# Will this change to a Trainium2 kernel pass its check?

The kernel runs 3 model parts in a row (f5, fnetb, gmlpl) on the 8 cores of one Trainium2 chip. It is written with Tile and Bass and kept as a source tree under src/, which a build step joins into one file. The check builds it, runs it in the instruction-level simulator with the race detector on, and compares the outputs with a reference. The source before the change passes.

## The change

~~~diff
--- a/src/fnetb/config.py
+++ b/src/fnetb/config.py
@@ -9,7 +9,7 @@
 for _s in range(2):
     SHARDS |= {f"fnetb_w_m{_s}up": (None, EIGHT), f"fnetb_b_m{_s}up": (EIGHT,), f"fnetb_w_m{_s}down": (EIGHT, None)}
 COS_D = Blocks("cd", 6, D, 3, "f5_out", "fn1_mix")
-SIN_D = Blocks("sd", 6, D, 3, "f5_out", "fn1_mix")
+SIN_D = Blocks("sd", 6, D, 3, ["f5_out", "f5_ffn"], "fn1_mix")
 WUP = [Blocks(f"wup{s}", 6, MINE, 6, ("fn0_mix", "fn0_rest")[s], ("f5_early", "gm_mix")[s]) for s in range(2)]
 WDOWN = [Blocks(f"wdown{s}", 3, D, 3, ("fn0_mix", "fn1_mix")[s], ("f5_early", "gm_mix")[s]) for s in range(2)]
 WEIGHTS = [COS_D, SIN_D, *WUP, *WDOWN]
--- a/src/fnetb/layer.py
+++ b/src/fnetb/layer.py
@@ -4,7 +4,7 @@
 NORM_ROWS = {f"{kind}{norm}{sub}": f"fnetb_{kind}_{norm}{sub}" for sub in range(2) for norm in "ab" for kind in "gb"}
 LOADS = [
     C.COS_D.some("fnetb_cos_d", (0,)), C.SIN_D.some("fnetb_sin_d", (0,)), ("f5_out", "ct_rows", tables.load_token_rows),
-    C.COS_D.some("fnetb_cos_d", (1,)), C.SIN_D.some("fnetb_sin_d", (1,)),
+    C.COS_D.some("fnetb_cos_d", (1,)), C.SIN_D.some("fnetb_sin_d", (1,), "fn0_mix"),
     *C.WUP[0].entries("fnetb_w_m0up"), *C.WDOWN[0].entries("fnetb_w_m0down"),
     *C.WUP[1].entries("fnetb_w_m1up"),
 ]
@@ -28,7 +28,7 @@
     meanwhile[1]()
     return (lambda s: got[s // 2][:, s % 2, :], list(got.values()), (env.x_next, 64, C.D)), lambda: [run_to_end(stage) for stage in (one, two)]
 def last(env, ex, g, x1, banks):
-    return ffn.run(env, ex, 1, g, x1, banks, aside=g == 0, keep_warm=g, before=2 * g, wait=g)
+    return ffn.run(env, ex, 1, g, x1, banks, aside=g == 0, keep_warm=5 * g, before=2 * g, wait=g)
 def end(stage):
     run_to_end(stage)
 def store_set(env, ex, g):
--- a/src/gmlpl/config.py
+++ b/src/gmlpl/config.py
@@ -6,14 +6,14 @@
 EPS = 1e-5
 SHARDS = {"gmlpl_g_s0": (EIGHT,), "gmlpl_b_s0": (EIGHT,), "gmlpl_w_out0": (EIGHT, None)}
 WSIDE = Blocks("wside", 8, MINE, 8, "fn1_mix", "fn1_ffn")
-WGATE = Blocks("wgate", 8, MINE, 8, "fn1_early", "gm_in")
-WOUT = Blocks("wout", 3, D, 3, "gm_in", "gm_out")
+WGATE = Blocks("wgate", 8, MINE, 8, "fn1_ffn", "gm_in")
+WOUT = Blocks("wout", 3, D, 3, "fn1_ffn", "gm_out")
 WEIGHTS = [WSIDE, WGATE, WOUT]
 BUFFERS = {"h_all": ([128, 2, INPUT], BF), "side_got": ([96, 128], F32), **{f"gm_gotq{q}": ([128, D], BF) for q in range(2)}, "out_all": ([128, 2, D], BF)}
 PLAN = [
     ("wpos", 1024, "f5_mod", "gm_mix"), ("wposT", 1024, "f5_ffn", "gm_out"), ("bpos", 512, "f5_mod", "gm_mix"),
     ("gm_gain", 32, "fn0_ffn", "gm_in"), ("gm_bias", 32, "fn0_ffn", "gm_in"), ("side_b", 1536, "fn1_ffn", "gm_in"),
-    ("gate_b", 32, "gm_in", "gm_mix"), ("wside_m", 4608, "fn1_ffn", "gm_in"), ("wgate_m", 4608, "fn1_early", "gm_mix"), ("g_s", 768, "fn1_ffn", "gm_mix"),
+    ("gate_b", 32, "gm_in", "gm_mix"), ("wside_m", 4608, "fn1_ffn", "gm_in"), ("wgate_m", 4608, "fn1_ffn", "gm_mix"), ("g_s", 768, "fn1_ffn", "gm_mix"),
     ("b_s", 768, "fn1_ffn", "gm_mix"), ("h_mine", 384, "fn1_ffn", "gm_in"),
     ("h_all", 3072, "fn1_mix", "gm_in"), ("gm_xT", 3072, "gm_in", "gm_in"), ("side", 1536, "gm_in", "gm_mix"),
     ("side_st", 64, "gm_in", "gm_mix"), ("side_row", 512, "gm_in", "gm_mix"), ("side_eps", 32, "gm_in", "gm_mix"), ("side_got", 512, "fn1_mix", "gm_mix"),
--- a/src/gmlpl/enter.py
+++ b/src/gmlpl/enter.py
@@ -13,7 +13,7 @@
             left, right, lo, size = terms[g][i]
             env.nc.tensor.matmul(ps[32 * g:32 * g + 32, lo:lo + size], left, right, start=True, stop=True)
     warm(env, 2)
-    norm = norms.Norm(env, "ln_in", 4, 256, C.EPS, 1, 1)
+    norm = norms.Norm(env, "ln_in", 4, 256, C.EPS, 1, 3)
     norm.measure(ps[:, 0:256])
     norm.root()
     h = env.sb("h_mine", [128, 192])
--- a/src/gmlpl/layer.py
+++ b/src/gmlpl/layer.py
@@ -5,15 +5,13 @@
 NORM_ROWS = {"g_in": "gmlpl_g_a0", "b_in": "gmlpl_b_a0", "g_s": "gmlpl_g_s0", "b_s": "gmlpl_b_s0"}
 EARLY_LOADS = [("f5_mod", "gm_pos", tables.load_token_weights)]
 LOADS = [("fn1_mix", "gm_side", lambda env: tables.input_weights(env, C.WSIDE, "bside", C.WIDE)),
-         ("fn1_early", "gm_gate", lambda env: tables.input_weights(env, C.WGATE, "bgate", 0)), ("gm_in", "gm_out", tables.output_weights)]
+         ("fn1_early", "gm_gate", lambda env: tables.input_weights(env, C.WGATE, "bgate", 0)), ("fn1_early", "gm_out", tables.output_weights)]
 def run(env, ex, y1, aside):
     w = env.w
     folded = w["folded"]
     enter.run(env, ex, y1)
     b = split.Split(env, "gm", 6, (2, 3, 4, 1))
-    begun = spatial.begin(env, b, folded.rows)
-    yield
-    every = ex.land("h_all", first=True)
+    begun, every = spatial.begin(env, b, folded.rows), ex.land("h_all", first=True)
     yield
     side, row = spatial.side_columns(env, b, begun, every, folded.w["side"], aside)
     ex.send("side_got", row[:], "R s t -> S (R s) t")
@@ -27,6 +25,7 @@
     yield
     env.enter("gm_mix")
     norm, mixed = spatial.run(env, side, got, *w["pos"], w["g_s"], w["b_s"])
+    yield
     got = leave.send(env, ex, norm, mixed, w["pos"][0], gateT, w["gm_out"][0])
     yield
     leave.finish(env, ex, got, w["gm_out"][1], y1)
--- a/src/schedule.py
+++ b/src/schedule.py
@@ -65,12 +65,12 @@
     next(cold)
     folded.join("gate", w["gm_gate"][0])
     folded.gate_bias(*w["gm_gate"], 6)
-    next(gm)
     f5.send_rest(ex, late, early)
     next(gm)
     next(cold)
     next(gm)
     f5.store_rest(env, ex)
+    next(gm)
     next(hot, None)
     next(cold, None)
     next(gm)
~~~

## Review

The diff moves one next(gm) in src/schedule.py from before f5.send_rest to after f5.store_rest, and src/gmlpl/layer.py loses one yield and gains another. Which steps of gm, hot and cold stand around lines 65 to 76, and in what order are the phases of the buffers entered before them?

~~~text
$ cat -n src/schedule.py | sed -n '1,80p'
1	from src.common import consts
2	from src.common.arena import Arena
3	from src.common.env import Env
4	from src.common.exchange import round_of
5	from src.common.order import run as run_to_end
6	from src.common.stream import Stream
7	from src.common.warm import warm
8	from src.f5 import config as f5_config, layer as f5
9	from src.fnetb import config as fnetb_config, layer as fnetb, mixing, tables as fnetb_tables
10	from src.gmlpl import config as gmlpl_config, layer as gmlpl, tables as gmlpl_tables
11	STAGES = ["start", "x0", "x1", "f5_mod", "f5_front", "f5_qkv", "f5_att", "f5_sent", "f5_out", "f5_norm", "f5_ffn",
12	          "fn0_mix", "fn0_ffn", "fn0_rest", "f5_early", "fn1_mix", "fn1_ffn", "fn1_early", "gm_in", "gm_mix", "gm_out", "end"]
13	LIMIT = 212800
14	def run(tc, ins, outs):
15	    plan = consts.PLAN + f5_config.PLAN + fnetb_config.PLAN + gmlpl_config.PLAN
16	    with tc.sbuf_pool(name="sbuf", bufs=1) as sbuf, tc.psum_pool(name="psum", bufs=1) as psum:
17	        env = Env(tc, ins, outs, Arena(sbuf, psum, plan, STAGES, LIMIT))
18	        env.stream = Stream(env)
19	        biases, norms = {**f5.BIASES, **fnetb.BIASES, **gmlpl.BIASES}, {**fnetb.NORM_ROWS, **gmlpl.NORM_ROWS}
20	        rows = [("f5_mod", name, lambda env, n=name: env.stream.row(n, env.ins[biases[n]])) for name in biases]
21	        rows += [("f5_qkv", f"row_{name}", lambda env, n=name: env.stream.row(n, env.ins[norms[n]])) for name in norms]
22	        late = [("f5_front", "late consts", lambda env: env.consts.late(env))]
23	        env.loads = f5.HEAD + f5.loads(rows, gmlpl.EARLY_LOADS) + late + fnetb.LOADS + gmlpl.LOADS + fnetb.LAST_LOADS
24	        with tc.manual_schedule():
25	            with round_of(env, {**f5_config.BUFFERS, **fnetb_config.FIRST_BUFFERS}) as ex:
26	                env.consts = consts.Consts(env, lambda: env.enter("start"))
27	                env.enter("x0")
28	                every, late, early = f5.run(env, ex)
29	                fillers = (lambda: (next(early), fnetb_tables.affine(env, 0, "b", (4, 0)), warm(env, 3),
30	                                    fnetb_tables.affine(env, 1, "a", (2, 3)), warm(env, 3)), lambda: env.enter("f5_early"))
31	                slot = lambda s: every[s // 2][:, s % 2, :]
32	                warm(env, 4, 3)
33	                begun = mixing.begin(env, 0, slot, every[1])
34	                x, complete = fnetb.first(env, ex, slot, [every[1], every[0]], (late, 64, 512), begun, fillers)
35	                early = run_to_end(early)
36	                begun, landed = mixing.begin(env, 1, x[0], x[1][0]), ex.landed["x1_all0"]
37	                complete()
38	                warm(env, 4)
39	            with round_of(env, {**f5_config.REST_BUFFERS, **fnetb_config.LAST_BUFFERS, **gmlpl_config.BUFFERS}) as ex:
40	                fnetb.resume(env, landed, "fn1_mix")
41	                tail(env, ex, mixing.run(env, 1, *x, begun), every, late, early)
42	def tail(env, ex, x1, every, late, early):
43	    env.enter("fn1_ffn")
44	    folded, w = gmlpl_tables.Folded(env, 1), env.w
45	    w["folded"] = folded
46	    hot, cold = fnetb.last(env, ex, 1, x1, (0, 1, 2, 3, 4)), fnetb.last(env, ex, 0, x1, (5, 6, 0, 1, 5))
47	    next(hot)
48	    next(cold)
49	    fnetb.resume(env, ex.landed["m1_all0"], "fn1_early")
50	    warm(env, 4)
51	    fnetb_tables.affine(env, 1, "b", (3, 4))
52	    gmlpl_tables.norms(env, (5, 6))
53	    folded.scale("side", w["gm_side"][0])
54	    folded.join("side", w["gm_side"][0])
55	    folded.side_bias(*w["gm_side"], 3)
56	    warm(env, 5)
57	    next(hot)
58	    next(cold)
59	    fnetb.resume(env, ex.landed["m1_got1q1"], "gm_in")
60	    f5.store_late(env, every)
61	    folded.scale("gate", w["gm_gate"][0], by_act=True)
62	    y1 = next(hot)
63	    gm = gmlpl.run(env, ex, y1, cold)
64	    next(gm)
65	    next(cold)
66	    folded.join("gate", w["gm_gate"][0])
67	    folded.gate_bias(*w["gm_gate"], 6)
68	    next(gm)
69	    f5.send_rest(ex, late, early)
70	    next(gm)
71	    next(cold)
72	    next(gm)
73	    f5.store_rest(env, ex)
74	    next(hot, None)
75	    next(cold, None)
76	    next(gm)
77	    for g in (1, 0):
78	        fnetb.store_set(env, ex, g)
79	    warm(env, 14)
80	    next(gm, None)
~~~

Lines 63 to 80 show five next(gm) before the last one and cold passed into gmlpl.run as aside; phases fn1_early and gm_in enter through fnetb.resume at lines 49 and 59. Which statements of src/gmlpl/layer.py fall between its yields, before and after the diff?

~~~text
$ cat -n src/gmlpl/layer.py | sed -n '1,45p'
1	from src.common import split
2	from src.common.section import Section
3	from src.gmlpl import config as C, enter, leave, spatial, tables
4	BIASES = {"bout": "gmlpl_b_out0"}
5	NORM_ROWS = {"g_in": "gmlpl_g_a0", "b_in": "gmlpl_b_a0", "g_s": "gmlpl_g_s0", "b_s": "gmlpl_b_s0"}
6	EARLY_LOADS = [("f5_mod", "gm_pos", tables.load_token_weights)]
7	LOADS = [("fn1_mix", "gm_side", lambda env: tables.input_weights(env, C.WSIDE, "bside", C.WIDE)),
8	         ("fn1_early", "gm_gate", lambda env: tables.input_weights(env, C.WGATE, "bgate", 0)), ("gm_in", "gm_out", tables.output_weights)]
9	def run(env, ex, y1, aside):
10	    w = env.w
11	    folded = w["folded"]
12	    enter.run(env, ex, y1)
13	    b = split.Split(env, "gm", 6, (2, 3, 4, 1))
14	    begun = spatial.begin(env, b, folded.rows)
15	    yield
16	    every = ex.land("h_all", first=True)
17	    yield
18	    side, row = spatial.side_columns(env, b, begun, every, folded.w["side"], aside)
19	    ex.send("side_got", row[:], "R s t -> S (R s) t")
20	    yield
21	    gateT = env.sb("gateT", [128, 3, 256])
22	    b.open_banks(3)
23	    wgate = folded.w["gate"]
24	    with Section(env, "gate", [b.xT, gateT, wgate, folded.columns]) as s:
25	        b.inner(s, gateT, lambda k, col, width: wgate[:, k, col:col + width], 6, folded.columns, [])
26	    got = ex.land("side_got", first=True)
27	    yield
28	    env.enter("gm_mix")
29	    norm, mixed = spatial.run(env, side, got, *w["pos"], w["g_s"], w["b_s"])
30	    got = leave.send(env, ex, norm, mixed, w["pos"][0], gateT, w["gm_out"][0])
31	    yield
32	    leave.finish(env, ex, got, w["gm_out"][1], y1)
~~~

Lines 63 to 80 of src/schedule.py show the order of the steps, and the diff's configs give WOUT, WGATE and SIN_D new phases. Where are the class Blocks and the arena defined in src?

~~~text
$ grep -rnE 'Blocks|class Arena|def (some|entries|enter|resume|load|plan|place|free|ready|take)\b|env\.loads|keep_warm' src
src/gmlpl/config.py:4:from src.common.stream import Blocks
src/gmlpl/config.py:8:WSIDE = Blocks("wside", 8, MINE, 8, "fn1_mix", "fn1_ffn")
src/gmlpl/config.py:9:WGATE = Blocks("wgate", 8, MINE, 8, "fn1_early", "gm_in")
src/gmlpl/config.py:10:WOUT = Blocks("wout", 3, D, 3, "gm_in", "gm_out")
src/schedule.py:23:        env.loads = f5.HEAD + f5.loads(rows, gmlpl.EARLY_LOADS) + late + fnetb.LOADS + gmlpl.LOADS + fnetb.LAST_LOADS
src/common/section.py:1:from src.common.stream import Blocks, Row
src/common/section.py:34:        elif isinstance(used, Blocks):
src/common/section.py:54:    def ready(self, token, *tiles):
src/common/section.py:55:        tiles = [t for tile in tiles for t in (tile.tiles if isinstance(tile, Blocks) else [tile])]
src/common/arena.py:41:class Arena:
src/common/stream.py:21:    def load(self, tile, pieces, engine=None, run=None):
src/common/stream.py:50:class Blocks:
src/common/stream.py:56:    def plan(self):
src/common/stream.py:58:    def entries(self, key, engine=None):
src/common/stream.py:61:    def some(self, key, tiles, stage=None):
src/common/stream.py:63:    def load(self, env, src, stage=None, engine=None, tiles=None):
src/common/env.py:14:    def enter(self, stage):
src/common/ffn.py:86:def plan(tag, width, hidden, first, last):
src/common/norms.py:4:    def __init__(self, env, tag, groups, width, eps, bank=None, keep_warm=0, before=0):
src/common/norms.py:6:        self.before, self.behind = before, keep_warm
src/common/norms.py:44:def plan(tag, groups, first, last):
src/fnetb/mixing.py:40:    norm = norms.Norm(env, f"ln_a{sub}", 2, C.W, C.EPS, keep_warm=6)
src/fnetb/config.py:4:from src.common.stream import Blocks
src/fnetb/config.py:11:COS_D = Blocks("cd", 6, D, 3, "f5_out", "fn1_mix")
src/fnetb/config.py:12:SIN_D = Blocks("sd", 6, D, 3, "f5_out", "fn1_mix")
src/fnetb/config.py:13:WUP = [Blocks(f"wup{s}", 6, MINE, 6, ("fn0_mix", "fn0_rest")[s], ("f5_early", "gm_mix")[s]) for s in range(2)]
src/fnetb/config.py:14:WDOWN = [Blocks(f"wdown{s}", 3, D, 3, ("fn0_mix", "fn1_mix")[s], ("f5_early", "gm_mix")[s]) for s in range(2)]
src/fnetb/layer.py:12:def resume(env, landed, stage):
src/fnetb/layer.py:20:    one, two = ffn.run(env, ex, 0, 1, x1, (0, 3, 2, 1, 4), keep_warm=7, before=2), ffn.run(env, ex, 0, 0, x1, (5, 6, 0, 1, 5), keep_warm=3, before=2)
src/fnetb/layer.py:31:    return ffn.run(env, ex, 1, g, x1, banks, aside=g == 0, keep_warm=g, before=2 * g, wait=g)
src/fnetb/ffn.py:5:def run(env, ex, sub, g, x1, banks, aside=False, keep_warm=0, before=0, wait=0):
src/fnetb/ffn.py:22:    norm = norms.Norm(env, f"ln_b{sub}{g}", 4, W, C.EPS, None if aside else banks[1], keep_warm, before)
src/build.py:158:def load(name):
src/build.py:181:    def place(name):
src/f5/config.py:4:from src.common.stream import Blocks
src/f5/config.py:20:WO = Blocks("wo", 8, D, 4, "f5_mod", "f5_ffn")
src/f5/config.py:21:WUP = Blocks("wup", 8, HID, 1, "f5_mod", "f5_early")
src/f5/config.py:22:WDOWN = Blocks("wdown", 16, D, 4, "f5_front", "f5_early")
src/f5/front.py:5:def load(env, *tiles):
src/f5/rope.py:4:def load(env):
(43 lines in all)
~~~

The grep places Blocks at src/common/stream.py:50 with plan at 56, entries at 58 and some at 61; the bytes' owner, Arena, is at src/common/arena.py:41. What do the phases of Blocks, a list of first phases as in SIN_D, and the stage argument of some turn into?

~~~text
$ cat -n src/common/stream.py | sed -n '1,80p'
1	from concourse import mybir
2	from src.common.env import F32
3	RING = 14
4	RUN = 2048
5	SHORT = 512
6	BIAS_ROWS = {
7	    "bout": ("bias", 0, 0, 1024),
8	    "bo": ("bias", 0, 1024, 1024), "bup": ("bias", 32, 0, 2048),
9	    "bdown": ("bias", 32, 2048, 1024), "bup0": ("bias", 0, 2048, 384), "bup1": ("bias", 0, 2432, 384),
10	    "bdown0": ("bias", 64, 0, 768), "bdown1": ("bias", 64, 768, 768),
11	    "bside": ("bias_gm", 0, 0, 384), "bgate": ("bias_gm", 0, 384, 384),
12	    **{f"{kind}{sub}": ("norms", 32 * sub, 768 * i, 768) for sub in range(2) for i, kind in enumerate(("ga", "ba", "gb", "bb"))},
13	    "g_in": ("norms", 64, 0, 1024), "b_in": ("norms", 64, 1024, 1024), "g_s": ("norms", 64, 2048, 384), "b_s": ("norms", 64, 2432, 384),
14	}
15	BIAS_BYTES = {"bias": 6144, "bias_gm": 1536, "norms": 6144}
16	class Stream:
17	    def __init__(self, env):
18	        self.env = env
19	        self.sems = [env.tc.alloc_semaphore(f"stream{i}") for i in range(RING)]
20	        self.n, self.gate = 0, None
21	    def load(self, tile, pieces, engine=None, run=None):
22	        if engine is self.env.nc.gpsimd:
23	            for dst, src in pieces:
24	                engine.dma_start(dst, src)
25	            return
26	        sem, gate, self.gate = self.sems[self.n % RING], self.gate, None
27	        self.n += 1
28	        with self.env.tc.tile_critical(name=f"load{self.n}", done={(sem, 16 * len(pieces)): [tile[:]]}) as section:
29	            if gate is not None:
30	                info = mybir.DependencyInfo(mybir.DependencyClass.Sync, mybir.DependencyReason.DATA)
31	                self.env.tc.add_manual_dep(section, gate.ins.name, info, reason="the exchange has the DMA engines first")
32	            for dst, src in pieces:
33	                (engine or self.env.nc.sync).dma_start(dst, src, max_dma_last_dim=run).then_inc(sem, 16)
34	    def hold(self, ins):
35	        self.gate = ins
36	    def row(self, name, src):
37	        tile_name, line, at, width = BIAS_ROWS[name]
38	        tile = self.env.bias[tile_name]
39	        view = tile[line:line + 1, at:at + width]
40	        engine = self.env.nc.gpsimd if tile_name == "norms" else self.env.nc.sync
41	        engine.dma_start(view, src.rearrange("(a n) -> a n", a=1))
42	        return Row(tile, view, self.env.consts.ones[line:line + 1, :])
43	class Row:
44	    def __init__(self, tile, view, ones):
45	        self.tile, self.view, self._ones = tile, view, ones
46	    def __call__(self, col, width):
47	        return self.view[:, col:col + width]
48	    def ones(self, n):
49	        return self._ones[:, 0:n]
50	class Blocks:
51	    def __init__(self, name, n_k, width, step, first, last):
52	        self.name, self.n_k, self.width, self.step, self.last = name, n_k, width, step, last
53	        n = n_k // step
54	        self.first = [first] * n if isinstance(first, str) else first
55	        self.tiles = [None] * n
56	    def plan(self):
57	        return [(f"{self.name}.{i}", 2 * self.step * self.width, first, self.last) for i, first in enumerate(self.first)]
58	    def entries(self, key, engine=None):
59	        stages = list(dict.fromkeys(self.first))
60	        return [(stage, self.name, lambda env, stage=stage: self.load(env, env.ins[key], stage, engine)) for stage in stages]
61	    def some(self, key, tiles, stage=None):
62	        return stage or self.first[tiles[0]], self.name, lambda env: self.load(env, env.ins[key], tiles=tiles)
63	    def load(self, env, src, stage=None, engine=None, tiles=None):
64	        for i, first in enumerate(self.first):
65	            if i in tiles if tiles else stage in (None, first):
66	                lo, tile = 128 * self.step * i, env.sb(f"{self.name}.{i}", [128, self.step, self.width])
67	                rows = src[lo:lo + 128 * self.step, :].rearrange("(k p) n -> p k n", p=128)
68	                view = tile[:]
69	                if self.step == 1:
70	                    view, rows = tile[:, 0, :], rows[:, 0, :]
71	                env.stream.load(tile, [(view, rows)], engine and getattr(env.nc, engine), RUN if 2 * self.width > RUN else None)
72	                self.tiles[i] = tile
73	        return self
74	    def __call__(self, k, col, width):
75	        return self.tiles[k // self.step][:, k % self.step, col:col + width]
76	def spread_row(env, name, row, groups, bank):
77	    width = row.view.shape[1] // groups
78	    t, ps, n = env.sb(name, [128, width]), env.ps(f"{name}_ps", bank), 128 // groups
79	    for g in range(groups):
80	        env.nc.tensor.matmul(ps[n * g:n * g + n, 0:width], row.ones(n), row(width * g, width), start=True, stop=True)
~~~

The grep places Arena at src/common/arena.py:41 in the same list that names Blocks.plan at src/common/stream.py:56. How does it pick an offset from first and last phase, and what happens when the placed bytes exceed LIMIT?

~~~text
$ cat -n src/common/arena.py | sed -n '1,80p'
1	import random
2	from concourse import mybir
3	ALIGN = 32
4	BANK = 2048
5	SEEDS = 60
6	def haste(placed, at, size, a, b):
7	    cost = 0
8	    for lo, hi, x, y in placed:
9	        if lo < at + size and at < hi:
10	            gap = a - y if y < a else x - b
11	            cost += {1: 8, 2: 3, 3: 1}.get(gap, 0)
12	    return cost
13	def fit(plan, stages, order, limit):
14	    placed, out, total = [], {}, 0
15	    for i in order:
16	        name, size, first, last = plan[i]
17	        a, b = stages.index(first), stages.index(last)
18	        size, at = -(-size // ALIGN) * ALIGN, 0
19	        for lo, hi, x, y in sorted(placed):
20	            if x <= b and a <= y and lo < at + size and at < hi:
21	                at = hi
22	        if at + size > limit:
23	            return None
24	        total += haste(placed, at, size, a, b)
25	        placed.append((at, at + size, a, b))
26	        out[name] = at
27	    return total, out
28	def solve(plan, stages, limit):
29	    assert len({e[0] for e in plan}) == len(plan), "two entries share a name"
30	    assert all(stages.index(a) <= stages.index(b) for _, _, a, b in plan), "an entry ends before it starts"
31	    fits = []
32	    for seed in range(SEEDS):
33	        rnd = random.Random(seed)
34	        weight = [e[1] * (1 + (0.5 * rnd.random() if seed else 0)) for e in plan]
35	        fits.append(fit(plan, stages, sorted(range(len(plan)), key=lambda i: -weight[i]), limit))
36	    fits = [f for f in fits if f]
37	    assert fits, f"no fit within {limit}; bytes per stage: {peaks(plan, stages)}"
38	    return min(fits, key=lambda f: f[0])[1]
39	def peaks(plan, stages):
40	    return {s: sum(size for _, size, a, b in plan if stages.index(a) <= i <= stages.index(b)) for i, s in enumerate(stages)}
41	class Arena:
42	    def __init__(self, sbuf, psum, plan, stages, limit):
43	        self.sbuf, self.psum = sbuf, psum
44	        self.offsets = solve(plan, stages, limit)
45	        self.sizes = {name: size for name, size, _, _ in plan}
46	    def tile(self, name, shape, dtype):
47	        words = 1
48	        for n in shape[1:]:
49	            words *= n
50	        size = words * mybir.dt.size(dtype)
51	        assert size <= self.sizes[name], f"{name}: {size} bytes, {self.sizes[name]} planned"
52	        return self.sbuf.tile(shape, dtype, name=name, offset=self.offsets[name])
53	    def bank(self, name, first, shape=(128, 512), dtype=mybir.dt.float32):
54	        return self.psum.tile(list(shape), dtype, name=name, offset=first * BANK)
~~~

Blocks.plan lists one range per tile and a late load stays inside it; Arena shares bytes only between disjoint phases and asserts on no fit. Hazards named: bytes at fn1_ffn (SBUF limit); tiles ending in gm_in used after the earlier gm_mix; banks of hot or cold against Split banks 2, 3, 4, 1 and spatial; stream ring counts; land order; warm banks. Which banks and yields has fnetb.last (src/schedule.py:46)?

~~~text
$ cat -n src/fnetb/ffn.py | sed -n '1,60p'
1	from src.common import norms, packed, split
2	from src.common.warm import warm
3	from src.fnetb import config as C
4	W = C.D // 4
5	def run(env, ex, sub, g, x1, banks, aside=False, keep_warm=0, before=0, wait=0):
6	    nc, w = env.nc, env.w
7	    tag = f"fn{sub}{g}"
8	    every = ex.gather_packed(f"m{sub}_all{g}", x1, 64, C.W, (g,))
9	    yield
10	    block = split.block_in_steps if aside else split.block
11	    parts = yield from block(env, tag, every, w[f"wup{sub}"], w[f"bup_c{sub}"], w[f"wdown{sub}"], C.D, banks[0:4])
12	    got = ex.scatter_parts(f"m{sub}_got{g}", parts)
13	    yield
14	    warm(env, wait)
15	    ps = env.ps(f"{tag}_down", banks[4])
16	    own = lambda c: packed.picks(env.consts.ident, x1, 64, C.W, range(32 * g, 32 * g + 32), W * c, W)
17	    if aside:
18	        yield ps, [*got, w[f"bdown{sub}"], x1, "fold", "ident"]
19	    mm = split.fold(env, ps, got, C.D, w[f"bdown{sub}"], own)
20	    if aside:
21	        yield mm
22	    norm = norms.Norm(env, f"ln_b{sub}{g}", 4, W, C.EPS, None if aside else banks[1], keep_warm, before)
23	    norm.measure(ps[:, 0:W])
24	    norm.root()
25	    out = env.sb(f"{tag}_out", [128, W])
26	    norm.apply(ps[:, 0:W], w[f"gb{sub}"][:], w[f"bb{sub}"][:], env.fp(f"{tag}_tmp", [128, W])[:], out[:])
27	    if sub == 0:
28	        yield ex.gather_packed(f"x1_all{g}", out, 32, W)
29	        for c in range(4):
30	            nc.scalar.copy(env.x_next[32 * g:32 * g + 32, W * c:W * c + W], out[32 * c:32 * c + 32, :])
31	    else:
32	        yield out
33	        ex.gather_packed(f"y1_all{g}", out, 32, W)
34	def store(env, ex, g):
35	    (env.nc.sync if g else env.nc.scalar).dma_start(env.outs[1][256 * g:256 * g + 256, :].rearrange("(p q) c -> p q c", q=2), ex[f"y1_all{g}"][:])
~~~

Lines 46 and 74 to 76 with lines 31 to 33 show fn10_out and fn11_out gathered after their norm; gm_mix and spatial.run now come before those gathers. The Split yields themselves are not shown here. Up to which phases are fn10_out, the ln_b tiles and the other tiles of src/fnetb/config.py planned?

~~~text
$ cat -n src/fnetb/config.py | sed -n '1,45p'
1	from src.common import norms
2	from src.common.cores import EIGHT
3	from src.common.env import BF
4	from src.common.stream import Blocks
5	T, D, HID, MINE = 512, 768, 3072, 384
6	EPS = 1e-6
7	ROWS, G, W = 64, 2, 384
8	SHARDS = {}
9	for _s in range(2):
10	    SHARDS |= {f"fnetb_w_m{_s}up": (None, EIGHT), f"fnetb_b_m{_s}up": (EIGHT,), f"fnetb_w_m{_s}down": (EIGHT, None)}
11	COS_D = Blocks("cd", 6, D, 3, "f5_out", "fn1_mix")
12	SIN_D = Blocks("sd", 6, D, 3, "f5_out", "fn1_mix")
13	WUP = [Blocks(f"wup{s}", 6, MINE, 6, ("fn0_mix", "fn0_rest")[s], ("f5_early", "gm_mix")[s]) for s in range(2)]
14	WDOWN = [Blocks(f"wdown{s}", 3, D, 3, ("fn0_mix", "fn1_mix")[s], ("f5_early", "gm_mix")[s]) for s in range(2)]
15	WEIGHTS = [COS_D, SIN_D, *WUP, *WDOWN]
16	GATHERED = [128, 2, D], BF
17	FIRST_BUFFERS = {f"{name}{g}": GATHERED for g in (1, 0) for name in ("m0_all", "x1_all")}
18	LAST_BUFFERS = {f"{name}{g}": GATHERED for g in (1, 0) for name in ("m1_all", "y1_all")}
19	FIRST_BUFFERS |= {f"m0_got{g}q{q}": ([128, D], BF) for g in (1, 0) for q in range(2)}
20	LAST_BUFFERS |= {f"m1_got{g}q{q}": ([128, D], BF) for g in (1, 0) for q in range(2)}
21	PLAN = [
22	    ("ct_rows", 1024, "f5_out", "f5_ffn"), ("st_rows", 1024, "f5_out", "f5_ffn"), ("ct", 1024, "f5_out", "fn1_mix"), ("table", 32, "f5_att", "f5_att"),
23	    ("bup_c0", 32, "f5_ffn", "f5_early"), ("bup_c1", 32, "f5_ffn", "gm_mix"),
24	    ("x_next", 1536, "fn0_ffn", "fn1_mix"),
25	]
26	for _s, _m, _end in ((0, "fn0_mix", "f5_early"), (1, "fn1_mix", "gm_mix")):
27	    PLAN += [(f"uT{_s}", 1536, ("f5_ffn", "f5_early")[_s], _m), (f"fn_tmp{_s}", 1536, _m, _m), (f"m_rows{_s}", 768, _m, _end), (f"m_out{_s}", 768, _m, _m)] + norms.plan(f"ln_a{_s}", G, _m, _m)
28	    PLAN += [(f"{_k}_a{_s}", 768, ("f5_ffn", "fn0_ffn")[_s], _m) for _k in "gb"] + [(f"{_k}_b{_s}", 384, ("fn0_ffn", "fn1_ffn")[_s], _end) for _k in "gb"]
29	    for _g in (1, 0):
30	        _a, _b = (("fn0_ffn", "f5_early"), ("fn1_ffn", "gm_mix" if _g == 0 else "fn1_ffn"))[_s]
31	        _first = "start" if _s == 0 else "fn1_mix"
32	        _t = f"fn{_s}{_g}"
33	        PLAN += [(f"m{_s}_all{_g}", 3072, _first, _b), *((f"m{_s}_got{_g}q{_q}", 1536, _first, _b) for _q in range(2)), (f"{_t}_xT", 3072, _a, _b),
34	                 (f"{_t}_hidT", 1536, _a, _b), *((f"{_t}_part{_q}", 1536, _a, _b) for _q in range(2)), (f"{_t}_tmp", 768, _a, _b)]
35	        PLAN += norms.plan(f"ln_b{_s}{_g}", 4, _a, _b)
36	for _g in range(2):
37	    PLAN += [(f"x1_all{_g}", 3072, "start", "fn1_mix"), (f"fn0{_g}_out", 384, "fn0_ffn", "f5_early"), (f"fn1{_g}_out", 384, "fn1_ffn", "end"), (f"y1_all{_g}", 3072, "fn1_mix", "end")]
38	for _w in WEIGHTS:
39	    PLAN += _w.plan()
~~~

Config lines 30 to 37 hold cold's tiles to gm_mix and fn10_out, fn11_out, y1_all to end, so gm_mix before lines 74 and 75 cuts no such range. What lies there was not shown. Still open: banks, loads, landings. Which banks and yields do the lines of src carry?

~~~text
$ grep -rnE 'env\.ps\(|open_banks|next\(aside|yield|enter\("(fn0_mix|gm_out|f5_ffn)|sin_d|"sd"|ex\.land\(' src
src/gmlpl/layer.py:15:    yield
src/gmlpl/layer.py:16:    every = ex.land("h_all", first=True)
src/gmlpl/layer.py:17:    yield
src/gmlpl/layer.py:20:    yield
src/gmlpl/layer.py:22:    b.open_banks(3)
src/gmlpl/layer.py:26:    got = ex.land("side_got", first=True)
src/gmlpl/layer.py:27:    yield
src/gmlpl/layer.py:31:    yield
src/gmlpl/tables.py:21:    ps = env.ps("wpos_ps", 6, (128, 2, 2, 128), BF)
src/gmlpl/tables.py:33:        self.env, self.nc, ps = env, env.nc, env.ps("gm_cols", bank, (128, 2, 8))
src/gmlpl/tables.py:54:        ps = self.env.ps("side_b_ps", bank, (1, C.MINE))
src/gmlpl/tables.py:62:        ps = self.env.ps("gate_b_ps", bank, (128, 3))
src/gmlpl/leave.py:8:    b.open_banks()
src/gmlpl/leave.py:13:    banks = [env.ps(f"y2_ps{i}", 3 + i) for i in range(2)]
src/gmlpl/enter.py:9:    ps = env.ps("in_ps", 0)
src/gmlpl/spatial.py:7:    b.open_banks()
src/gmlpl/spatial.py:20:    total, used = next(aside)
src/gmlpl/spatial.py:31:        s.ready(s.mark("pe", next(aside)), total)
src/gmlpl/spatial.py:41:    ps = env.ps("side_back", 6, (128, 2, 8, 6))
src/gmlpl/spatial.py:43:    mixed = [env.ps(f"mixed_ps{c}", 3 + c) for c in range(3)]
src/common/warm.py:4:        fill(env, n, env.ps("warm", bank))
src/common/split.py:11:    def open_banks(self, n=4):
src/common/split.py:12:        self.ps = [self.env.ps(f"{self.tag}_ps{i}", bank) for i, bank in enumerate(self.banks[:n])]
src/common/split.py:64:    b.open_banks()
src/common/split.py:67:    yield
src/common/split.py:68:    b.open_banks(3)
src/common/split.py:77:    b.open_banks()
src/common/split.py:82:    yield
src/common/stream.py:78:    t, ps, n = env.sb(name, [128, width]), env.ps(f"{name}_ps", bank), 128 // groups
src/common/stream.py:84:    t, ps = env.sb(name, [128, 3], F32), env.ps(f"{name}_ps", bank)
src/common/ffn.py:16:    def open_banks(self, up=True, down=True):
src/common/ffn.py:18:        self.t_ps = [env.ps(f"{tag}_t{i}", banks[i], (128, 4, 128), BF) for i in range(2)]
src/common/ffn.py:19:        self.up_ps = [env.ps(f"{tag}_u{i}", banks[2 + i]) for i in range(len(self.chunks))] if up else []
src/common/ffn.py:20:        self.down_ps = env.ps(f"{tag}_d", banks[5]) if down else None
src/common/ffn.py:70:        self.open_banks()
src/common/ffn.py:77:        self.open_banks(down=False)
src/common/ffn.py:78:        spare = self.env.ps("warm", BANK)
src/common/ffn.py:81:        yield
src/common/ffn.py:82:        self.open_banks(up=False)
src/common/ffn.py:83:        self.takers, spare = ("act", "act"), self.env.ps("warm", BANK)
(85 lines in all)
~~~

The grep shows spatial.begin opening all Split banks (2, 3, 4, 1) before cold's step, side_columns taking next(aside) twice, and banks 6 and 3 to 5 in the mixing part of spatial; its 40 lines did not reach the fn0_mix and sin_d parts. In src/common/split.py, what do lines 60 to 84 do between the yields, and which banks does block_in_steps open when?

~~~text
$ cat -n src/common/split.py | sed -n '8,87p'
8	        self.xT = env.sb(f"{tag}_xT", [128, n_blocks, 2, 128]) if n_blocks else None
9	        if n_blocks:
10	            claim(env, self.xT[0:1, n_blocks // 2, 0, 0:1], self.xT[0:1, 0, 0, 0:1])
11	    def open_banks(self, n=4):
12	        self.ps = [self.env.ps(f"{self.tag}_ps{i}", bank) for i, bank in enumerate(self.banks[:n])]
13	        self.free, self.used = [None] * n, 0
14	    def bank(self, s):
15	        i = self.held + self.used % (len(self.ps) - self.held)
16	        self.used += 1
17	        s.touch(self.ps[i])
18	        s.need("pe", self.free[i])
19	        return self.ps[i], i
20	    def turn(self, s, every):
21	        tokens, at = [], 0
22	        for part, engine in enumerate(("dve", "act", "dve")):
23	            n = -(-(self.n_blocks - at) // (3 - part))
24	            ps, i = self.bank(s)
25	            view = ps[:].bitcast(BF)[:, 0:n * 256].rearrange("p (k q t) -> p k q t", k=n, q=2)
26	            for k in range(n):
27	                for q in range(2):
28	                    lo = 128 * (at + k)
29	                    mm = self.nc.tensor.transpose(view[:, k, q, :], every[:, q, lo:lo + 128], self.env.consts.ident[:])
30	            s.need(engine, s.mark("pe", mm))
31	            copy = self.nc.scalar.copy if engine == "act" else self.nc.vector.tensor_copy
32	            self.free[i] = s.mark(engine, copy(self.xT[:, at:at + n], view))
33	            tokens.append(self.free[i])
34	            at += n
35	        return tokens
36	    def inner(self, s, out, w, n_k, bias, tokens):
37	        last = []
38	        for c in range(3):
39	            ps, i = self.bank(s)
40	            for k in range(n_k):
41	                if k % 2 == 0:
42	                    s.need("pe", tokens[min(3 * k // n_k, 2)] if tokens else None)
43	                mm = self.nc.tensor.matmul(ps[:, 0:T], w(k, 128 * c, 128), self.xT[:, k].rearrange("p q t -> p (q t)"), start=k == 0, stop=k == n_k - 1)
44	            s.need("act", s.mark("pe", mm))
45	            self.free[i] = s.mark("act", self.nc.scalar.activation(out[:, c, :], ps[:, 0:T], ACT.Gelu_apprx_tanh, bias=bias[:, c:c + 1]))
46	            last.append(self.free[i])
47	        return last
48	    def partial(self, s, parts, zT, w, width, tokens):
49	        half, tokens = width // 2, [None] * (3 - len(tokens)) + tokens
50	        for q in range(2):
51	            for n in range(2):
52	                ps, i = self.bank(s)
53	                for c in range(3):
54	                    s.need("pe", tokens[c])
55	                    mm = packed.full(self.nc, ps[:, 0:half], zT[:, c, 128 * q:128 * q + 128], w(c, half * n, half), c == 0, c == 2)
56	                engine = ("dve", "act")[n]
57	                s.need(engine, s.mark("pe", mm))
58	                copy = self.nc.scalar.copy if n else self.nc.vector.tensor_copy
59	                self.free[i] = s.mark(engine, copy(parts[q][:, half * n:half * n + half], ps[:, 0:half]))
60	                s.ready(self.free[i], parts[q])
61	def block_in_steps(env, tag, every, wup, bup, wdown, width, banks):
62	    b = Split(env, tag, 6, banks)
63	    hidT, parts = env.sb(f"{tag}_hidT", [128, 3, T]), parts_of(env, tag, width)
64	    b.open_banks()
65	    with Section(env, f"{tag}_0", [b.xT, hidT, every, wup, bup, "ident"]) as s:
66	        b.inner(s, hidT, wup, 6, bup, b.turn(s, every))
67	    yield
68	    b.open_banks(3)
69	    with Section(env, f"{tag}_1", [hidT, wdown]) as s:
70	        b.partial(s, parts, hidT, wdown, width, [None])
71	    return parts
72	def parts_of(env, tag, width):
73	    return [env.sb(f"{tag}_part{q}", [128, width]) for q in range(2)]
74	def block(env, tag, every, wup, bup, wdown, width, banks):
75	    b = Split(env, tag, 6, banks)
76	    hidT, parts = env.sb(f"{tag}_hidT", [128, 3, T]), parts_of(env, tag, width)
77	    b.open_banks()
78	    with Section(env, tag, [b.xT, hidT, every, wup, bup, wdown, "ident"]) as s:
79	        tokens = b.turn(s, every)
80	        b.partial(s, parts, hidT, wdown, width, b.inner(s, hidT, wup, 6, bup, tokens))
81	    return parts
82	    yield
83	def fold(env, ps, got, width, bias, extra):
84	    w = width // 4
85	    return packed.rows_by_weight(env.nc, ps, 4, w, w, lambda q: env.consts.fold[:, q, :], lambda q, col, size: got[q][:, col:col + size], 2, bias, extra)
~~~

Lines 61 to 71 show block_in_steps opening 5, 6, 0, 1 (src/schedule.py:58), then 5, 6, 0 (line 65); block yields nothing after hot's parts. Split gm sits in 2, 3, 4, 1 from the same first step as before. The diff moves ex.land of h_all ahead of cold's scatter: what does src/common/exchange.py wait on, and can another send raise that count?

~~~text
$ cat -n src/common/exchange.py | sed -n '1,80p'
1	from contextlib import contextmanager
2	from src.common.cores import ALL
3	class Round:
4	    def __init__(self, env, cc, buffers):
5	        self.env, self.cc, self.buffers = env, cc, buffers
6	        self.sems, self.sent, self.landed = dict(zip(buffers, cc.sems)), {}, {}
7	    def __getitem__(self, name):
8	        return self.buffers[name]
9	    def _send(self, name, transfers, how, sizes):
10	        self.sent[name] = sum(self.cc.remote_dma_broadcast_einops(out, in_, remote_sem=self.sems[name], sizes=sizes or None, **{how: pattern})
11	                  for out, in_, pattern in transfers)
12	    def land(self, name, first=False):
13	        buf = self.buffers[name]
14	        self.landed[name] = self.cc.wait_inc(self.sems[name], self.sent[name], acquire=[buf[:]], block_collective=first)
15	        return buf
16	    def send(self, name, in_, pattern, **sizes):
17	        self._send(name, [(self.buffers[name][:], in_, pattern)], "repeat", sizes)
18	    def gather(self, name, in_, pattern, **sizes):
19	        self.send(name, in_, pattern, **sizes)
20	        return self.land(name)
21	    def send_packed(self, name, tile, n, w, sets=(0,), lo=0):
22	        buf, moves = self.buffers[name], []
23	        hi = lo + buf.shape[2]
24	        for i, s in enumerate(sets):
25	            for piece in range(lo // w, -(-hi // w)):
26	                a, b, at = max(lo, w * piece), min(hi, w * piece + w), n * piece + 32 * s
27	                moves.append((buf[:, 2 * i:2 * i + 2, a - lo:b - lo], tile[at:at + 32, a - w * piece:b - w * piece], "R (p q) c -> S (R p) q c"))
28	        self._send(name, moves, "repeat", {"p": 16})
29	    def gather_packed(self, name, *args):
30	        self.send_packed(name, *args)
31	        return self.land(name)
32	    def scatter(self, name, in_):
33	        flat = lambda t: t.rearrange("p a b -> p (a b)") if len(t.shape) == 3 else t
34	        self._send(name, [(flat(self.buffers[name][:]), flat(in_), "R (S p) f -> S (R p) f")], "rearrange", {})
35	        return self.land(name)
36	    def scatter_parts(self, name, parts):
37	        return [self.scatter(f"{name}q{q}", part[:]) for q, part in enumerate(parts)]
38	@contextmanager
39	def round_of(env, shapes):
40	    buffers = {name: env.sb(name, *spec) for name, spec in shapes.items()}
41	    with env.tc.collective(replica_groups=ALL, shared_outs=[b[:] for b in buffers.values()], sems=len(buffers)) as cc:
42	        yield Round(env, cc, buffers)
~~~

Lines 6 to 14 give every buffer its own semaphore, so no other send reaches the h_all count; what block_collective blocks was not read and stays open. The diff also delays sd.1 to fn0_mix, while src/schedule.py:33 calls mixing.begin for sub 0. In src/fnetb/mixing.py, is that phase entered before the first read of the second sine block?

~~~text
$ cat -n src/fnetb/mixing.py | sed -n '1,60p'
1	from src.common import norms, packed
2	from src.common.section import Section, claim
3	from src.common.warm import warm
4	from src.fnetb import config as C
5	HALVES = ((0, 1, 2, 6, 7, 8), (3, 4, 5, 9, 10, 11))
6	def begin(env, sub, every, tile):
7	    ps, ct, uT = [env.ps(f"u_ps{sub}{i}", i, (128, 3, 128)) for i in range(2)], env.w["ct"], env.sb(f"uT{sub}", [128, 6, 128])
8	    claim(env, uT[0:1, 0, 0:1], uT[0:1, 3, 0:1])
9	    with Section(env, f"mixing{sub}_1", [*ps, ct, tile]) as s:
10	        for half in range(2):
11	            for j in range(3):
12	                f = 128 * (3 * half + j)
13	                for slot in (2, 3):
14	                    mm = env.nc.tensor.matmul(ps[half][:, j, :], every(slot)[:, f:f + 128], ct[:, slot].rearrange("p h i -> p (h i)"), start=j == 0 and slot == 2, stop=False)
15	        s.mark("pe", mm)
16	    return ps, uT
17	def products(env, sub, every, tiles, own, begun):
18	    nc, w, ident, (ps, uT) = env.nc, env.w, env.consts.ident, begun
19	    out, ready = env.ps(f"y_ps{sub}", 2), []
20	    with Section(env, f"mixing{sub}", [uT, *ps, out, w["ct"], w["cd"], w["sd"], own[0], *tiles[1:], "ident"]) as s:
21	        for half in range(2):
22	            for j in range(3):
23	                f = 128 * (3 * half + j)
24	                for slot in (0, 1):
25	                    angles = w["ct"][:, slot].rearrange("p h i -> p (h i)")
26	                    mm = nc.tensor.matmul(ps[half][:, j, :], every(slot)[:, f:f + 128], angles, start=False, stop=slot == 1 and j == 2)
27	            engine, copy = (("act", nc.scalar.copy), ("dve", nc.vector.tensor_copy))[half]
28	            s.need(engine, s.mark("pe", mm))
29	            ready.append(s.mark(engine, copy(uT[:, 3 * half:3 * half + 3, :], ps[half][:])))
30	        lhs = lambda k: uT[:, k % 6, 64 * (k // 6):64 * (k // 6) + 64]
31	        residual = lambda g: packed.picks(ident, own[0], *own[1:], range(64), C.W * g, C.W)
32	        for half, ks in enumerate(HALVES):
33	            s.need("pe", ready[half])
34	            mm = packed.rows_by_weight(nc, out, C.G, C.W, C.W, lhs, packed.two(w["cd"], w["sd"], 6), 12, ks=ks,
35	                                       extra=residual if half else None, opens=not half, closes=bool(half))
36	        s.mark("pe", mm)
37	    return out
38	def run(env, sub, every, tiles, own, begun):
39	    ps, w = products(env, sub, every, tiles, own, begun), env.w
40	    norm = norms.Norm(env, f"ln_a{sub}", 2, C.W, C.EPS, keep_warm=6)
41	    norm.measure(ps[:, 0:C.W])
42	    norm.root()
43	    x1 = env.sb(f"m_rows{sub}", [128, C.W])
44	    norm.apply(ps[:, 0:C.W], w[f"ga{sub}"][:], w[f"ba{sub}"][:], env.fp(f"fn_tmp{sub}", [128, C.W])[:], x1[:])
45	    return x1
~~~

Line 20 names w["sd"] in products, which mixing.run calls; lines 6 to 16 of begin do not touch it, and this file does not enter fn0_mix. A gate set ahead of the load could also hold it. In src/fnetb/layer.py, whose LOADS hunk is in the diff, does first enter fn0_mix before mixing.run, and what does resume hold?

~~~text
$ cat -n src/fnetb/layer.py | sed -n '1,48p'
1	from src.common.order import run as run_to_end
2	from src.fnetb import config as C, ffn, mixing, tables
3	BIASES = {"bup0": "fnetb_b_m0up", "bdown0": "fnetb_b_m0down", "bup1": "fnetb_b_m1up", "bdown1": "fnetb_b_m1down"}
4	NORM_ROWS = {f"{kind}{norm}{sub}": f"fnetb_{kind}_{norm}{sub}" for sub in range(2) for norm in "ab" for kind in "gb"}
5	LOADS = [
6	    C.COS_D.some("fnetb_cos_d", (0,)), C.SIN_D.some("fnetb_sin_d", (0,)), ("f5_out", "ct_rows", tables.load_token_rows),
7	    C.COS_D.some("fnetb_cos_d", (1,)), C.SIN_D.some("fnetb_sin_d", (1,)),
8	    *C.WUP[0].entries("fnetb_w_m0up"), *C.WDOWN[0].entries("fnetb_w_m0down"),
9	    *C.WUP[1].entries("fnetb_w_m1up"),
10	]
11	LAST_LOADS = C.WDOWN[1].entries("fnetb_w_m1down")
12	def resume(env, landed, stage):
13	    env.stream.hold(landed)
14	    env.enter(stage)
15	def first(env, ex, every, tiles, own, begun, meanwhile):
16	    resume(env, ex.landed["y1_all"], "fn0_mix")
17	    x1 = mixing.run(env, 0, every, tiles, own, begun)
18	    env.enter("fn0_ffn")
19	    env.x_next = env.sb("x_next", [64, C.D])
20	    one, two = ffn.run(env, ex, 0, 1, x1, (0, 3, 2, 1, 4), keep_warm=7, before=2), ffn.run(env, ex, 0, 0, x1, (5, 6, 0, 1, 5), keep_warm=3, before=2)
21	    next(one)
22	    next(two)
23	    meanwhile[0]()
24	    resume(env, ex.landed["m0_all0"], "fn0_rest")
25	    for stage in (one, two):
26	        next(stage)
27	    got = {1: next(one), 0: next(two)}
28	    meanwhile[1]()
29	    return (lambda s: got[s // 2][:, s % 2, :], list(got.values()), (env.x_next, 64, C.D)), lambda: [run_to_end(stage) for stage in (one, two)]
30	def last(env, ex, g, x1, banks):
31	    return ffn.run(env, ex, 1, g, x1, banks, aside=g == 0, keep_warm=g, before=2 * g, wait=g)
32	def end(stage):
33	    run_to_end(stage)
34	def store_set(env, ex, g):
35	    ffn.store(env, ex, g)
~~~

Yes: first enters fn0_mix at line 16 before mixing.run at line 17, and resume holds the y1_all landing. The sd.1 load therefore comes before its first named reader. Still open: the SBUF fit over all plans, block_collective, the warm counts, and the bodies of spatial.run and output_weights. Does the check accept the change with these points unread?

## Verdict

1. The change delays sd.1, plans WGATE, wgate_m and WOUT from fn1_ffn, loads WOUT at fn1_early, lands h_all before cold's scatter, puts spatial.run before the y1_all gathers, and raises two warm counts.
2. sd.1: layer.py:16 (fnetb) enters fn0_mix before mixing.run at 17; mixing.py:20 names sd and begin (6-16) does not. The gate is y1_all's landing, likely independent of sd.1. Likely safe.
3. Bytes: hot's tiles of config.py:33-35 end at fn1_ffn, yet hot's fold and norm come at schedule.py:62, after fn1_early and gm_in; fn11_out and y1_all1, for the gather at 74, last to end. WGATE, wgate_m and WOUT now overlap that phase, so arena.py:20 keeps them apart from hot and WSIDE. Closed for these tiles. Whether every plan fits 212800 is open; likely yes.
4. Earlier gm_mix: cold's tiles last to gm_mix, fn10_out, fn11_out and y1_all to end (config.py:30-37). Closed for these.
5. Banks: cold's later step opens 5, 6, 0 (split.py:68), gm's Split 2, 3, 4, 1. fn10_down in bank 5 gets its norm at schedule.py:71, before spatial's bank 5. Closed on order.
6. h_all, the heaviest risk: each buffer has its own semaphore (exchange.py:6), and the landing follows enter.run, which likely sends h_all. block_collective is unread, so a deadlock stays open; likely none, as h_all needs nothing from m1_got0.
7. Warm counts, spatial.run and output_weights are unread and open; weighed as harmless.

Forecast: passes.

## The check

~~~text
tile_stack_f5_fnetb_gmlpl.py: 34 modules, 1747 lines
Relative error of output 0 in the simulator: 2.362e-03
Relative error of output 1 in the simulator: 4.553e-03
Relative error of output 2 in the simulator: 6.138e-03
1 passed
~~~

## What the pass rests on

The check passed, so no hazard fired in the run, which shows no reason. The diff moves spatial.run ahead of cold's last step, and fn10_down and the third mixed tile likely share bank 5. In src/gmlpl/spatial.py, which lines take fn10_down through aside, and which lines first open and write the mixed banks?

~~~text
$ cat -n src/gmlpl/spatial.py | sed -n '1,70p'
1	from src.common import norms, packed
2	from src.common.section import Section
3	from src.common.warm import warm
4	from src.common.env import ACT, ALU, F32
5	from src.gmlpl import config as C
6	def begin(env, b, bside):
7	    b.open_banks()
8	    b.held = 2
9	    for ps in b.ps[0:2]:
10	        for part in range(2):
11	            packed.full(env.nc, ps[:, 0:C.MINE], env.consts.ones[0:1, 0:128], bside[:, part, :], part == 0, False)
12	    eps, eye = env.fp("side_eps", [12, 1]), env.consts.ident_f
13	    env.nc.vector.tensor_tensor(eps[:], eye[0:12, 2:3], eye[0:12, 8:9], ALU.add)
14	    env.nc.vector.tensor_scalar(eps[:], eps[:], C.EPS * C.WIDE / 8, None, ALU.mult)
15	    return eps
16	def side_columns(env, b, eps, every, wside, aside):
17	    nc, k = env.nc, env.consts
18	    side, st = env.sb("side", [128, 2, C.MINE]), env.fp("side_st", [128, 2, 6])
19	    row = env.fp("side_row", [12, 128])
20	    total, used = next(aside)
21	    with Section(env, "side", [b.xT, *b.ps[0:2], every, side, st, eps, wside, "ident", "ident_f", *used]) as s:
22	        tokens, taken = b.turn(s, every), []
23	        for q, ps in enumerate(b.ps[0:2]):
24	            for j in range(6):
25	                if j % 2 == 0:
26	                    s.need("pe", tokens[j // 2])
27	                mm = packed.full(nc, ps[:, 0:C.MINE], b.xT[:, j, q, :], wside[:, j, :], False, j == 5)
28	            s.need("act", s.mark("pe", mm))
29	            s.need("dve", s.mark("act", nc.scalar.activation(side[:, q, :], ps[:, 0:C.MINE], ACT.Gelu_apprx_tanh)))
30	            taken.append(s.mark("dve", nc.vector.bn_stats(st[:, q, :], side[:, q, :])))
31	        s.ready(s.mark("pe", next(aside)), total)
32	        ps, i = b.bank(s)
33	        s.need("pe", *taken)
34	        mm = nc.tensor.transpose(ps[0:12, 0:128], st[:].rearrange("p q s -> p (q s)"), k.ident_f[:])
35	        s.need("dve", s.mark("pe", mm))
36	        b.free[i] = s.mark("dve", nc.vector.tensor_scalar(row[:], ps[0:12, 0:128], eps[:], None, ALU.add))
37	        s.ready(b.free[i], row)
38	    return side, row
39	def run(env, side, got, wposT, bpos, g_s, b_s):
40	    nc, k = env.nc, env.consts
41	    ps = env.ps("side_back", 6, (128, 2, 8, 6))
42	    nc.tensor.transpose(ps[:].rearrange("p q r s -> p r q s"), got[:], k.ident_f[0:96, 0:96])
43	    mixed = [env.ps(f"mixed_ps{c}", 3 + c) for c in range(3)]
44	    for c, out in enumerate(mixed):
45	        nc.tensor.matmul(out[:, 0:C.T].rearrange("p (q t) -> p q t", q=2), k.ones[0:1, 0:128], bpos, start=True, stop=False)
46	        for q in range(2):
47	            nc.tensor.matmul(out[:, 0:C.T], b_s[:, 128 * c:128 * c + 128], wposT[:, q, :], start=False, stop=False)
48	    warm(env, 4)
49	    mv = env.sb("side_mv", [128, 2, 2], F32)
50	    for q in range(2):
51	        nc.vector.bn_aggr(mv[:, q, :], ps[:, q, :, :].rearrange("p r s -> p (r s)"))
52	    norms.rstd(env, mv[:, :, 1])
53	    norm = env.sb("side_n", [128, 2, C.MINE])
54	    tmp = env.sb("side_tmp", [128, 2, C.MINE])
55	    for q in range(2):
56	        nc.vector.scalar_tensor_tensor(tmp[:, q, :], side[:, q, :], mv[:, q, 0:1], g_s[:], ALU.subtract, ALU.mult)
57	    for q in range(2):
58	        nc.vector.tensor_scalar(norm[:, q, :], tmp[:, q, :], mv[:, q, 1:2], None, ALU.mult)
59	    return norm, mixed
60	def gated(env, s, zT, norm, mixed, wposT, gateT):
61	    tokens = []
62	    for c, ps in enumerate(mixed):
63	        for q in range(2):
64	            mm = env.nc.tensor.matmul(ps[:, 0:C.T], norm[:, q, 128 * c:128 * c + 128], wposT[:, q, :], start=False, stop=q == 1)
65	        s.need("dve", s.mark("pe", mm))
66	        tokens.append(s.mark("dve", env.nc.vector.tensor_tensor(zT[:, c, :], ps[:, 0:C.T], gateT[:, c, :], ALU.mult)))
67	    return tokens
~~~

Line 20 takes fn10_down as total, line 31 draws cold's fold, and lines 43 to 47 open banks 3, 4, 5 and write them. In the docs of Tile, what happens when a tile at a fixed offset is opened while an earlier tile there still has a later reader: a slot wait, a release, or an error?

~~~text
$ grep -rnE 'overlap|waiting for tile slot|tile slot|released? (before|after)|use.after.release|potentially conflicting' docs
(library or docs, not printed)
~~~

The grep pointed to docs/trainium-docs/programming-models/02-tile.md:48, on tiles placed by offset: overlap is allowed, and a first write waits for tiles written earlier there; the rest of that line was cut. What does the remainder of lines 44 to 56 say of a read of the older tile after the newer one was written?

~~~text
$ cat -n docs/trainium-docs/programming-models/02-tile.md | sed -n '44,56p'
(library or docs, not printed)
~~~

Line 48 says a first write waits for the last use of the older tile on its bytes; it did not say what follows if that use comes later in the order. Cold's norm of fn10_down passes bank None in src/fnetb/ffn.py:22. In src/common/norms.py, which engines do measure, root and apply use, TensorE among them?

~~~text
$ cat -n src/common/norms.py | sed -n '1,46p'
1	from src.common.env import ALU
2	from src.common.warm import warm
3	class Norm:
4	    def __init__(self, env, tag, groups, width, eps, bank=None, keep_warm=0, before=0):
5	        self.env, self.nc, self.tag, self.G, self.bank = env, env.nc, tag, groups, bank
6	        self.before, self.behind = before, keep_warm
7	        self.apart = env.fp(f"{tag}_ap", [128, groups + 1, 6])
8	        floor(env.nc, self.apart[:, groups, :], eps * width * (groups if bank is None else 1))
9	    def measure(self, src):
10	        nc, k, apart = self.nc, self.env.consts, self.apart
11	        if self.bank is None:
12	            nc.vector.bn_stats(apart[:, 0, :], src)
13	            have = 1
14	            for n in (64, 32)[:self.G // 2]:
15	                for at in range(0, 128, n):
16	                    other = at ^ n
17	                    nc.vector.tensor_copy(apart[at:at + n, have:2 * have, :], apart[other:other + n, 0:have, :])
18	                have *= 2
19	            warm(self.env, self.before + self.behind)
20	            self.all = apart[:].rearrange("p g s -> p (g s)")
21	            return
22	        own = self.env.fp(f"{self.tag}_st", [128, 1, 6])
23	        nc.vector.bn_stats(own[:, 0, :], src)
24	        nc.vector.tensor_tensor(apart[:, 0:self.G, :], k.apart, own[:].to_broadcast([128, self.G, 6]), ALU.mult)
25	        warm(self.env, self.before)
26	        ps = self.env.ps(f"{self.tag}_ps", self.bank, (128, 6 * self.G + 6))
27	        nc.tensor.matmul(ps[:], k.same_row, apart[:].rearrange("p g s -> p (g s)"), start=True, stop=True)
28	        warm(self.env, self.behind)
29	        self.all = ps[:]
30	    def root(self):
31	        self.mv = self.env.fp(f"{self.tag}_mv", [128, 2])
32	        self.nc.vector.bn_aggr(self.mv[:], self.all)
33	        rstd(self.env, self.mv[:, 1:2])
34	    def center(self, out, src):
35	        self.nc.vector.tensor_scalar(out, src, self.mv[:, 0:1], self.mv[:, 1:2], ALU.subtract, ALU.mult)
36	    def apply(self, src, gain, bias, tmp, out):
37	        self.nc.vector.scalar_tensor_tensor(tmp, src, self.mv[:, 0:1], gain, ALU.subtract, ALU.mult)
38	        self.nc.vector.scalar_tensor_tensor(out, tmp, self.mv[:, 1:2], bias, ALU.mult, ALU.add)
39	def floor(nc, slot, eps):
40	    nc.vector.memset(slot, 0.0)
41	    nc.vector.memset(slot[:, 2:3], eps)
42	def rstd(env, var):
43	    env.nc.gpsimd.tensor_tensor(var, var, env.consts.minus_half[0:var.shape[0], 0:var.shape[1]], ALU.pow)
44	def plan(tag, groups, first, last):
45	    return [(f"{tag}_st", 32, first, last), (f"{tag}_ap", 24 * groups + 24, first, last), (f"{tag}_mv", 32, first, last)]
~~~

For cold's norm, with bank None and warm counts of 0, measure, root and apply use VectorE and GpSimd. A norm just behind spatial.run may therefore still pass; behind leave.send, VectorE stands first at the gating reads of src/gmlpl/spatial.py:66. Does the build still order bank 5 when cold's norm comes after leave.send?

Cold's norm stands ahead of spatial.run, so fn10_down in bank 5 has its last use before mixed_ps2 opens there. With both remaining steps of cold moved behind leave.send, the TensorE write at src/gmlpl/spatial.py:45 waits for that last use on VectorE, while VectorE likely stands at the gating product of line 66, which needs later TensorE products on the mixed banks. That is a cycle of two engine orders and one slot wait, so Tile's scheduler should refuse it.

~~~diff
--- a/src/schedule.py
+++ b/src/schedule.py
@@ -67,13 +67,13 @@
     folded.gate_bias(*w["gm_gate"], 6)
     f5.send_rest(ex, late, early)
     next(gm)
-    next(cold)
     next(gm)
     f5.store_rest(env, ex)
     next(gm)
     next(hot, None)
+    next(gm)
+    next(cold)
     next(cold, None)
-    next(gm)
     for g in (1, 0):
         fnetb.store_set(env, ex, g)
     warm(env, 14)
~~~

Likely a deadlock at the build: Tile's scheduler should report instructions waiting for a tile slot, with mixed_ps2 in bank 5 waiting for the release of fn10_down, and the simulator should never start.

~~~text
tile_stack_f5_fnetb_gmlpl.py: 34 modules, 1747 lines
E   concourse.bass_interp.DeadlockException: Deadlock detected!
E   Tile mixed_ps2_2814 (needed by I-2821, InstMatmult from src/gmlpl/spatial.py:45) is waiting for a slot of tag 'offset=10240 bytes=2048 bufs=1 align_bytes=32' of pool 'psum' (bufs=1); all of that tag's slots are held by fn10_down_2691.
E   If the tiles on a line above must be live at the same time, raise bufs= for their tag or give some of them another tag.
E   If tiles on the same bytes must be live at the same time, give one of them other bytes, for example with offset= or a larger ring window.
Core 0 deadlocked waiting for tile slot mixed_ps2_2814 (space=PSUM, bytes=262144, tag=Some("offset=10240 bytes=2048 bufs=1 align_bytes=32_psum_98")) in I-2821
(cores stuck: [0]; every core's waits and its program are in check.log)
1 failed
~~~

## Why

In the changed order cold's norm, the last step that reads fn10_down, still comes before spatial.run opens mixed_ps2; both tiles sit in PSUM bank 5. The change moves spatial.run ahead of the y1_all gathers, but not ahead of that norm. With cold's norm and gather moved behind leave.send, the build failed: mixed_ps2, needed by the matmul at src/gmlpl/spatial.py:45, waited for the slot held by fn10_down. Of the two moved steps only the norm reads fn10_down. The message prints the slot wait, not where VectorE stood, and no run tried the norm between spatial.run and leave.send. The SBUF fit, the earlier h_all landing and the sd.1 delay were not isolated. In these runs, bank 5 held with cold's norm ahead of spatial.run and deadlocked with it behind leave.send.

Read before the verdict: src/schedule.py:1-80, src/gmlpl/layer.py:1-45, src/common/stream.py:1-80, src/common/arena.py:1-80, src/fnetb/ffn.py:1-60, src/fnetb/config.py:1-45, src/common/split.py:8-87, src/common/exchange.py:1-80, src/fnetb/mixing.py:1-60, src/fnetb/layer.py:1-48.
